# Will this change to a Trainium2 kernel pass its check?

The kernel runs 3 model parts in a row (gptneo, difft, gpt2xl) on the 8 cores of one Trainium2 chip. It is written with Tile and Bass and kept as a source tree under src/, which a build step joins into one file. The check builds it, runs it in the instruction-level simulator with the race detector on, and compares the outputs with a reference. The source before the change passes.

## The change

~~~diff
--- a/src/gpt2xl/qkv.py
+++ b/src/gpt2xl/qkv.py
@@ -1,3 +1,4 @@
+from src.common.evac import evac
 from src.common.matmul import weights_still
 from src.common.norm import blocks, mean_f32, mean_of, norm, spread
 from src.common.types import ALU, BF16, F32
@@ -32,9 +33,9 @@
                 spots = qz[64 * half : 64 * half + 64, pair, :, :].rearrange("p g (i w) -> p g i w", w=34)[:, :, :, half]
                 nc.vector.tensor_copy(out=spots, in_=qT[64 * half : 64 * half + 64, pair, :].rearrange("p (g i) -> p g i", i=GROUP))
         elif what == "k":
-            nc.vector.tensor_scalar(out=kT[:, pair, :, PAST], in0=bank, scalar1=bias, scalar2=None, op0=ALU.add)
+            evac(ctx, kT[:, pair, :, PAST], bank, bias=bias, on="act")
         else:
-            nc.vector.tensor_scalar(out=vT[:, pair, :], in0=bank, scalar1=bias, scalar2=None, op0=ALU.add)
+            evac(ctx, vT[:, pair, :], bank, bias=bias, on="act")
     def weight(k, m):
         col = "qkv".index(m[0]) * QKV + m[1] * 128
         return ctx.xw["qkv"](k)[:, col : col + 128]
--- a/src/schedule.py
+++ b/src/schedule.py
@@ -58,15 +58,15 @@
     x_load.values(c)
 def d_qb(c):
     y0, y1 = Output(c, 0, "g.nat.b", g_config.slots("b"), g_config.D), Output(c, 1, "d.nat.a", d_config.slots("a"), d_config.D)
-    main = chain(d_qkv.qkv(c, "b"), x_qkv.qkv(c), y0.turn(c.arena["g.y.b"], y0.width), lazily(lambda: y1.turn(c.arena["d.y.a"], y1.width)))
-    weave(main, (chain(d_finish.finish(c, "a"), x_qkv.first_norm(c)), 5, 1), (d_attn.attention(c, "b"), 5, 2.5))
+    main = chain(d_qkv.qkv(c, "b"), y0.turn(c.arena["g.y.b"], y0.width), lazily(lambda: y1.turn(c.arena["d.y.a"], y1.width)), x_qkv.qkv(c))
+    weave(main, (chain(d_finish.finish(c, "a"), x_qkv.first_norm(c)), 8, 1), (d_attn.attention(c, "b"), 5, 2.5))
     sent = output.send(c, "y0b", [y0, y1])
     c.stores.append(("y0b", [y0, y1], sent, [token_tiles(c, 0, g_config.CHUNKS["b"], g_config.OWN), token_tiles(c, 1, d_config.CHUNKS["a"], d_config.OWN)]))
 def d_ab(c):
     x_load.weights_o(c)
     d_oproj.project_whole(c, "b")
 def x_a(c):
-    weave(chain(x_attn.attention(c), x_oproj.project(c)), (d_oproj.middle(c, "b"), 4, 2))
+    weave(chain(x_attn.attention(c), x_oproj.project(c)), (d_oproj.middle(c, "b"), 8, 1.5))
 def d_ub(c):
     c.stream.gate(c.ex["d.h1.b"].exchange.got[1])
     x_load.weights2(c)
~~~

## Review

The change moves x_qkv.qkv behind the two turns in d_qb, sends its k and v evacuations to the activation engine through evac, and alters the weave numbers of one side in d_qb and one in x_a. In src/schedule.py, which phases stand before and after d_qb and x_a, and what does each of them emit?

~~~text
$ cat -n src/schedule.py | sed -n '1,80p'
1	from src.common import consts, output
2	from src.common.order import chain, lazily, part, run, weave
3	from src.common.output import Output, token_tiles
4	from src.common.shared import open_exchange
5	from src.difft import attn as d_attn, config as d_config, ffn as d_ffn, finish as d_finish, load as d_load, oproj as d_oproj, qkv as d_qkv
6	from src.gpt2xl import attn as x_attn, config as x_config, ffn as x_ffn, load as x_load, oproj as x_oproj, qkv as x_qkv
7	from src.gptneo import attn as g_attn, config as g_config, ffn as g_ffn, finish as g_finish, load as g_load, oproj as g_oproj, qkv as g_qkv
8	def start(c):
9	    g_load.rows(c)
10	    consts.make(c)
11	    g_load.columns(c)
12	    g_qkv.layer_norm(c)
13	    weights = g_load.weights1(c)
14	    run(part(weights, 4))
15	    g_load.more_columns(c)
16	    d_load.small(c)
17	    c.stream.gate(c.ex["g.h0.a"].exchange.got[1])
18	    run(weights)
19	    x_load.small(c)
20	    c.stream.gate(c.ex["g.h0.b"].exchange.got[1])
21	    c.down = g_load.weights_down(c)
22	    run(g_load.weights2(c), g_load.weights_up(c), part(c.down, 2))
23	def prepare(c):
24	    c.g.turn()
25	    yield True
26	    yield from g_load.residual(c)
27	    yield True
28	    d_load.work(c)
29	    yield True
30	    c.x.turn()
31	def g_qa(c):
32	    weave(g_qkv.qkv(c, "a"), (prepare(c), 4, 1))
33	def g_qb(c):
34	    weave(g_qkv.qkv(c, "b"), (chain(g_attn.attention(c, "a"), g_oproj.project(c, "a")), 1, 0.8))
35	    c.stream.gate(c.ex["g.o.a"].exchange.got[1])
36	    run(c.down)
37	def g_ob(c):
38	    d_load.weights1(c)
39	    weave(g_attn.attention(c, "b"), (g_oproj.middle(c, "a"), 1, 1.3))
40	    g_oproj.project_whole(c, "b")
41	def g_fa(c):
42	    weave(chain(g_ffn.up(c, "a"), g_ffn.down(c, "a")), (g_oproj.middle(c, "b"), 9, 2.5), (g_finish.sums(c, "a"), 28, 4))
43	def g_ub(c):
44	    y = Output(c, 0, "g.nat.a", g_config.slots("a"), g_config.D)
45	    weave(g_ffn.up(c, "b"), (chain(g_finish.finish(c, "a"), y.turn(c.arena["g.y.a"], y.width)), 4, 1), (d_qkv.qkv(c, "a"), 11, 1.2))
46	    c.stream.gate(c.ex["d.h0.a"].exchange.got[1])
47	    d_load.weights2(c)
48	    sent = output.send(c, "y0a", [y])
49	    c.stores = [("y0a", [y], sent, [token_tiles(c, 0, g_config.CHUNKS["a"], g_config.OWN)])]
50	def g_db(c):
51	    x_load.raw_keys(c)
52	    weave(g_ffn.down(c, "b"), (chain(d_attn.attention(c, "a"), d_oproj.project(c, "a")), 1, 0.9), (d_oproj.middle(c, "a"), 13, 1), (g_finish.sums(c, "b"), 13, 3))
53	    output.store(c, *c.stores.pop())
54	def d_fa(c):
55	    weave(chain(x_load.keys(c), d_ffn.up(c, "a"), d_ffn.down(c, "a")), (g_finish.finish(c, "b"), 6, 2))
56	    x_load.weights1(c)
57	    c.stream.gate(c.ex["d.h0.b"].exchange.got[1])
58	    x_load.values(c)
59	def d_qb(c):
60	    y0, y1 = Output(c, 0, "g.nat.b", g_config.slots("b"), g_config.D), Output(c, 1, "d.nat.a", d_config.slots("a"), d_config.D)
61	    main = chain(d_qkv.qkv(c, "b"), x_qkv.qkv(c), y0.turn(c.arena["g.y.b"], y0.width), lazily(lambda: y1.turn(c.arena["d.y.a"], y1.width)))
62	    weave(main, (chain(d_finish.finish(c, "a"), x_qkv.first_norm(c)), 5, 1), (d_attn.attention(c, "b"), 5, 2.5))
63	    sent = output.send(c, "y0b", [y0, y1])
64	    c.stores.append(("y0b", [y0, y1], sent, [token_tiles(c, 0, g_config.CHUNKS["b"], g_config.OWN), token_tiles(c, 1, d_config.CHUNKS["a"], d_config.OWN)]))
65	def d_ab(c):
66	    x_load.weights_o(c)
67	    d_oproj.project_whole(c, "b")
68	def x_a(c):
69	    weave(chain(x_attn.attention(c), x_oproj.project(c)), (d_oproj.middle(c, "b"), 4, 2))
70	def d_ub(c):
71	    c.stream.gate(c.ex["d.h1.b"].exchange.got[1])
72	    x_load.weights2(c)
73	    x_load.weights3(c)
74	    output.store(c, *c.stores.pop())
75	    weave(d_ffn.up(c, "b"), (x_oproj.middle(c), 3, 2))
76	def d_db(c):
77	    d_ffn.down_whole(c, "b")
78	def x_f(c):
79	    x_ffn.open_rows(c)
80	    x_ffn.up(c)
~~~

The change also edits src/gpt2xl/qkv.py. Which tiles does x_qkv.qkv read and write, and on which engines, before the change?

~~~text
$ cat -n src/gpt2xl/qkv.py | sed -n '1,41p'
1	from src.common.matmul import weights_still
2	from src.common.norm import blocks, mean_f32, mean_of, norm, spread
3	from src.common.types import ALU, BF16, F32
4	from src.gpt2xl.config import B, D, EPS, GROUP, KD, OWN, OWNERS, PAST, QKV, SCALE, ZPITCH
5	def first_norm(ctx):
6	    a, nc, n = ctx.arena, ctx.nc, OWN
7	    x3, h = a.new("x.x3", [128, KD, n], BF16), ctx.ex["x.h0"]
8	    nc.gpsimd.memset(x3[:, KD - 1, :], 0.0)
9	    nc.gpsimd.memset(h.own(0)[:, KD - 1, :], 0.0)
10	    odd = a["d.y.a"][:].rearrange("p k (j two) -> p k j two", two=2)[:, :, :, 1]
11	    nc.vector.tensor_copy(out=x3[:, 0:12, :], in_=odd)
12	    nc.vector.tensor_copy(out=x3[0:64, 12, :], in_=odd[0:64, 0, :])
13	    yield from norm(ctx, h, x3, D, n, EPS, ctx.x("g_a"), ctx.x("b_a"), mean_of(ctx, x3, D, n))
14	    yield True
15	    x3b = a.new("x.x3b", [128, KD, n], F32)
16	    nc.vector.tensor_tensor(out=x3b[:], in0=x3[:], in1=spread(ctx.x("b_o"), n), op=ALU.add)
17	    mean_f32(ctx, a.new("x.mean", [128, n], F32)[:], x3b[:], D, n)
18	def sequences(gathered):
19	    rows = dict(blocks(D))
20	    return lambda k: gathered(k)[0 : rows[k], 0:OWNERS, :]
21	def qkv(ctx):
22	    a, nc = ctx.arena, ctx.nc
23	    qT, vT = a.new("x.qT", [128, 2, B], F32), a.new("x.vT", [128, 2, B], F32)
24	    kT, qz = a["x.kT"], a.new("x.qz", [128, 2, 3, ZPITCH], BF16)
25	    nc.vector.memset(qz[:], 0.0)
26	    def done(m, bank):
27	        what, pair = m
28	        bias = ctx.x(f"b_{what}", pair)
29	        if what == "q":
30	            nc.vector.tensor_scalar(out=qT[:, pair, :], in0=bank, scalar1=bias, scalar2=SCALE, op0=ALU.add, op1=ALU.mult)
31	            for half in range(2):
32	                spots = qz[64 * half : 64 * half + 64, pair, :, :].rearrange("p g (i w) -> p g i w", w=34)[:, :, :, half]
33	                nc.vector.tensor_copy(out=spots, in_=qT[64 * half : 64 * half + 64, pair, :].rearrange("p (g i) -> p g i", i=GROUP))
34	        elif what == "k":
35	            nc.vector.tensor_scalar(out=kT[:, pair, :, PAST], in0=bank, scalar1=bias, scalar2=None, op0=ALU.add)
36	        else:
37	            nc.vector.tensor_scalar(out=vT[:, pair, :], in0=bank, scalar1=bias, scalar2=None, op0=ALU.add)
38	    def weight(k, m):
39	        col = "qkv".index(m[0]) * QKV + m[1] * 128
40	        return ctx.xw["qkv"](k)[:, col : col + 128]
41	    yield from weights_still(ctx, [((what, pair), 128) for what in "qkv" for pair in range(2)], range(KD), weight, sequences(ctx.ex["x.h0"]), B, done, unit=24)
~~~

The change calls the helper in src/common/evac.py with on set to act. What instruction does evac emit for that value, and which arguments does it accept?

~~~text
$ cat -n src/common/evac.py | sed -n '1,17p'
1	from src.common.types import ACTF, ALU
2	def evac(ctx, out, in_, scale=None, bias=None, on=None):
3	    nc = ctx.nc
4	    if on is None:
5	        ctx.turn += 1
6	        on = "dve" if ctx.turn % 5 in (1, 3) else "act"
7	    if on == "act":
8	        if scale is None and bias is None:
9	            nc.scalar.copy(out=out, in_=in_)
10	        else:
11	            nc.scalar.activation(out=out, in_=in_, func=ACTF.Identity, bias=0.0 if bias is None else bias, scale=1.0 if scale is None else scale)
12	    elif scale is None and bias is None:
13	        nc.vector.tensor_copy(out=out, in_=in_)
14	    elif bias is None:
15	        nc.vector.tensor_scalar_mul(out=out, in0=in_, scalar1=scale)
16	    else:
17	        nc.vector.tensor_scalar(out=out, in0=in_, scalar1=1.0 if scale is None else scale, scalar2=bias, op0=ALU.mult, op1=ALU.add)
~~~

schedule.py imports chain, weave and lazily from src/common/order.py. How does weave use the two numbers that the change alters, and when does each generator begin?

~~~text
$ cat -n src/common/order.py | sed -n '1,25p'
1	def run(*stages):
2	    for stage in stages:
3	        for _ in stage:
4	            pass
5	def weave(main, *sides):
6	    due = [float(start) for _, start, _ in sides]
7	    open_ = [True] * len(sides)
8	    for unit, _ in enumerate(main, 1):
9	        for n, (stage, _, every) in enumerate(sides):
10	            while open_[n] and unit >= due[n]:
11	                open_[n] = next(stage, None) is not None
12	                due[n] += every
13	    for n, (stage, _, _) in enumerate(sides):
14	        if open_[n]:
15	            run(stage)
16	def chain(*stages):
17	    for stage in stages:
18	        yield from stage
19	def part(stage, units):
20	    for _ in range(units):
21	        if next(stage, None) is None:
22	            return
23	        yield True
24	def lazily(make):
25	    yield from make()
~~~

The order.py lines show weave giving a side its first step at the unit its first number names and further steps spaced by its second number, counted in units of main, with whatever remains run after main. Hazards: y1.turn reading d.y.a before its writer is emitted, x_qkv.qkv meeting x.h0 too early, x.kT engine order. How many units does d_qkv.qkv yield for chunk b?

~~~text
$ cat -n src/difft/qkv.py | sed -n '1,50p'
1	from src.common.evac import evac
2	from src.common.matmul import tokens_still
3	from src.common.transpose import turn
4	from src.common.types import ALU, BF16, F32
5	from src.difft.config import CHUNKS, E, KD, OWN, SCALE, T, VE, tokens
6	def rotate(ctx, g, bank):
7	    nc, trig = ctx.nc, ctx.arena["d.trig"]
8	    view = bank.rearrange("p (h two a) -> p h two a", h=4, two=2)
9	    cos = trig[:, 0, g, :].unsqueeze(1).unsqueeze(1).broadcast_to([128, 4, 2, 48])
10	    sin = trig[:, 1, g, :].unsqueeze(1).broadcast_to([128, 4, 48])
11	    by_cos = ctx.work.tile([128, 4, 2, 48], F32, name="by_cos", tag="by_cos", bufs=1)
12	    by_sin = ctx.work.tile([128, 4, 2, 48], F32, name="by_sin", tag="by_sin", bufs=1)
13	    out = ctx.work.tile([128, 4, 2, 48], BF16, name="turned", tag="turned")
14	    nc.vector.tensor_tensor(out=by_cos[:], in0=view, in1=cos, op=ALU.mult)
15	    nc.vector.tensor_tensor(out=by_sin[:, :, 0, :], in0=view[:, :, 1, :], in1=sin, op=ALU.mult)
16	    nc.vector.tensor_tensor(out=by_sin[:, :, 1, :], in0=view[:, :, 0, :], in1=sin, op=ALU.mult)
17	    nc.vector.tensor_tensor(out=out[:, :, 0, :], in0=by_cos[:, :, 0, :], in1=by_sin[:, :, 0, :], op=ALU.subtract)
18	    nc.vector.tensor_tensor(out=out[:, :, 1, :], in0=by_cos[:, :, 1, :], in1=by_sin[:, :, 1, :], op=ALU.add)
19	    return out[:].rearrange("p h two a -> p h (two a)")
20	def qkv(ctx, c):
21	    a, nc = ctx.arena, ctx.nc
22	    if c == "a":
23	        a.new("d.kT", [E, 2, T], BF16)
24	        a.new("d.v", [128, 4, VE], BF16)
25	    qT = a.new(f"d.qT.{c}", [E, 2, tokens(c)], BF16)
26	    rows = a.new(f"d.h0n.{c}", [128, KD, tokens(c)], BF16)
27	    h0 = ctx.ex[f"d.h0.{c}"]
28	    for p in range(h0.pieces):
29	        (k0, k1), view = h0.span(p), h0.received(p)
30	        for j in range(len(CHUNKS[c])):
31	            out = rows[:, k0:k1, j * 128 : (j + 1) * 128].rearrange("p k (r i) -> p r k i", r=8)
32	            (nc.vector.tensor_copy if (j + p) % 2 else nc.scalar.copy)(out=out, in_=view[:, :, :, j * OWN : (j + 1) * OWN])
33	    turned = []
34	    def turn_last():
35	        j, g, heads = turned.pop()
36	        view = turn(ctx, [heads[:, h, :] for h in range(4)], 128, E)
37	        evac(ctx, qT[:, :, j * 128 : (j + 1) * 128], view[:, 0:2, :], scale=SCALE)
38	        evac(ctx, a["d.kT"][:, :, g * 128 : (g + 1) * 128], view[:, 2:4, :])
39	    for j, g in enumerate(CHUNKS[c]):
40	        def done(col, bank):
41	            if col:
42	                evac(ctx, a["d.v"][:, g, :], bank)
43	            else:
44	                turned.append((j, g, rotate(ctx, g, bank)))
45	        for n, _ in enumerate(tokens_still(ctx, lambda k: rows[:, k, j * 128 : (j + 1) * 128], 128, range(KD), [(0, 2 * VE, "mm"), (2 * VE, VE, "mm")],
46	                                           lambda k, col: ctx.dw["qkv"](k)[:, col : col + (VE if col else 2 * VE)], done)):
47	            if n == 0 and j:
48	                turn_last()
49	            yield True
50	    turn_last()
~~~

Evac with on set to act, given a bias and no scale as in the change, emits nc.scalar.activation with Identity, that bias and scale 1.0. The delayed side of d_qb starts with d_finish.finish. Which steps does src/difft/finish.py yield, and where does it create d.y.a?

~~~text
$ cat -n src/difft/finish.py | sed -n '1,7p'
1	from src.common.types import BF16
2	from src.difft.config import KD, slots
3	def finish(ctx, c):
4	    a, n = ctx.arena, slots(c)
5	    y = a.new(f"d.y.{c}", [128, KD, n], BF16)
6	    yield from ctx.ex[f"d.d.{c}"].sums(y)
7	    ctx.nc.vector.tensor_add(out=y[:], in0=y[:], in1=a[f"d.x1.{c}"][:])
~~~

first_norm reads d.y.a and hands x.h0 to norm. How many steps does norm in src/common/norm.py yield, and on which of them are the exchange writes and sends of x.h0 emitted?

~~~text
$ cat -n src/common/norm.py | sed -n '1,58p'
1	from src.common.rsqrt import rsqrt
2	from src.common.types import ACTF, ALU, AXIS, BF16, F32
3	def blocks(count):
4	    return [(k, min(128, count - 128 * k)) for k in range(-(-count // 128))]
5	def spread(column, n):
6	    return column.unsqueeze(2).broadcast_to([column.shape[0], column.shape[1], n])
7	def over_blocks(row, k):
8	    return row.unsqueeze(1).broadcast_to([row.shape[0], k, row.shape[1]])
9	def column_sums(ctx, x, count, n):
10	    bank = ctx.mm("st")[:, 0:n]
11	    todo = blocks(count)
12	    for k, p in todo:
13	        ctx.nc.tensor.matmul(bank, lhsT=ctx.arena["c.ones16"][0:p, :], rhs=x[0:p, k, :], start=k == 0, stop=k == len(todo) - 1)
14	    return bank
15	def parts(count, k0=0, k1=None):
16	    full, rest = divmod(count, 128)
17	    k1 = full + bool(rest) if k1 is None else k1
18	    return [(128, slice(k0, min(k1, full)))] + ([(rest, slice(full, full + 1))] if rest and k1 > full else [])
19	def rsqrt_of(ctx, sums, count, eps):
20	    return rsqrt(ctx, sums, eps, 1.0 / count)
21	def mean_of(ctx, x16, count, n, plus=None):
22	    mean = ctx.small.tile([128, n], F32, name="mean", tag="mean", bufs=2)
23	    sums = column_sums(ctx, x16, count, n)
24	    if plus is None:
25	        ctx.nc.vector.tensor_scalar_mul(out=mean[:], in0=sums, scalar1=1.0 / count)
26	    else:
27	        ctx.nc.vector.scalar_tensor_tensor(out=mean[:], in0=sums, scalar=1.0 / count, in1=plus, op0=ALU.mult, op1=ALU.add)
28	    return mean
29	def norm(ctx, out, x, count, n, eps, gain, bias=None, mean=None):
30	    nc, k = ctx.nc, -(-count // 128)
31	    c = x
32	    if mean is not None:
33	        c = ctx.sums.tile([128, k, n], F32, name="centred", tag="centred")
34	        for p, ks in parts(count):
35	            nc.vector.tensor_tensor(out=c[0:p, ks, :], in0=x[0:p, ks, :], in1=over_blocks(mean[0:p, :], ks.stop - ks.start), op=ALU.subtract)
36	    sq = ctx.sums.tile([128, k, n], BF16, name="squares", tag="squares")
37	    for p, ks in parts(count):
38	        nc.scalar.activation(out=sq[0:p, ks, :], in_=c[0:p, ks, :], func=ACTF.Square)
39	    yield True
40	    r = rsqrt_of(ctx, column_sums(ctx, sq, count, n), count, eps)
41	    scaled = c if mean is not None else ctx.sums.tile([128, k, n], F32, name="scaled", tag="centred")
42	    for piece in range(out.pieces):
43	        k0, k1 = out.span(piece)
44	        for p, ks in parts(count, k0, k1):
45	            own = out.own(piece)[0:p, ks.start - k0 : ks.stop - k0, :]
46	            part = scaled[0:p, ks, :]
47	            nc.vector.tensor_tensor(out=part, in0=c[0:p, ks, :], in1=over_blocks(r[0:p, :], ks.stop - ks.start), op=ALU.mult)
48	            nc.vector.tensor_tensor(out=own if bias is None else part, in0=part, in1=spread(gain[0:p, ks], n), op=ALU.mult)
49	            if bias is not None:
50	                nc.vector.tensor_tensor(out=own, in0=part, in1=spread(bias[0:p, ks], n), op=ALU.add)
51	        out.send(piece)
52	def mean_f32(ctx, out, x, count, n):
53	    nc = ctx.nc
54	    total = ctx.small.tile([128, n], F32, name="block_sum", tag="block_sum", bufs=2)
55	    nc.vector.tensor_reduce(out=total[:], in_=x.rearrange("p k n -> p n k"), axis=AXIS.X, op=ALU.add)
56	    bank = ctx.mm("st")[:, 0:n]
57	    nc.tensor.matmul(bank, lhsT=ctx.arena["c.ones"][:], rhs=total[:], start=True, stop=True)
58	    nc.vector.tensor_scalar_mul(out=out, in0=bank, scalar1=1.0 / count)
~~~

The main stage of d_qb is built on tokens_still for d_qkv.qkv and on weights_still with unit set to 24 for x_qkv.qkv. Where do they yield, and when do they call done?

~~~text
$ cat -n src/common/matmul.py | sed -n '1,29p'
1	UNIT = 8
2	def weights_still(ctx, outs, ks, weight, moving, n, done, kind="mm", lead=0, pieces=1, unit=UNIT):
3	    count, ks = 0, list(ks)
4	    cut = len(ks) // pieces
5	    groups = [outs[:lead]] * bool(lead) + [[o] for o in outs[lead:]]
6	    for group in groups:
7	        banks = [ctx.mm(kind) for _ in group]
8	        for piece in range(pieces if len(group) > 1 else 1):
9	            part = ks[piece * cut : (piece + 1) * cut] if len(group) > 1 else ks
10	            for (m, rows), bank in zip(group, banks):
11	                for k in part:
12	                    ctx.nc.tensor.matmul(bank[0:rows, 0:n], lhsT=weight(k, m), rhs=moving(k), start=k == ks[0], stop=k == ks[-1])
13	                    count += 1
14	                    if k != ks[-1] and count % unit == 0:
15	                        yield True
16	                if part[-1] == ks[-1]:
17	                    done(m, bank[0:rows, 0:n])
18	                    if count % unit == 0:
19	                        yield True
20	def tokens_still(ctx, tokens, rows, ks, cols, weight, done):
21	    banks = {c: ctx.mm(kind) for c, _, kind in cols}
22	    for i, k in enumerate(ks):
23	        for c, width, _ in cols:
24	            ctx.nc.tensor.matmul(banks[c][0:rows, 0:width], lhsT=tokens(k), rhs=weight(k, c), start=i == 0, stop=i == len(ks) - 1)
25	        if i % 4 == 3 and i < len(ks) - 1:
26	            yield True
27	    for c, width, _ in cols:
28	        done(c, banks[c][0:rows, 0:width])
29	    yield True
~~~

y0.turn and y1.turn now come ahead of x_qkv.qkv, and output.send follows the weave. How many steps does turn yield in src/common/output.py, and which tiles does it use?

~~~text
$ cat -n src/common/output.py | sed -n '1,35p'
1	from src.common import rank0
2	from src.common.evac import evac
3	from src.common.transpose import turn
4	from src.common.types import BF16
5	STRIP = 512
6	class Output:
7	    def __init__(self, ctx, which, name, n, width):
8	        self.ctx, self.which, self.name, self.n, self.width = ctx, which, name, n, width
9	        self.rows = ctx.arena.new(name, [n, width], BF16)
10	        self.recv = ctx.nc.dram_tensor("recv_" + name.replace(".", "_"), [8, n, width], BF16)
11	    def turn(self, y, count):
12	        for d in range(0, count // 128, 4):
13	            blocks = range(d, min(d + 4, count // 128))
14	            bank = turn(self.ctx, [y[:, k, :] for k in blocks], 128, self.n)
15	            evac(self.ctx, self.rows[:, d * 128 : (d + len(blocks)) * 128].rearrange("p (b r) -> p b r", r=128), bank)
16	            yield True
17	        rest = count % 128
18	        if rest:
19	            evac(self.ctx, self.rows[:, count - rest : count], turn(self.ctx, [y[0:rest, count // 128, :]], rest, self.n)[:, 0, :])
20	            yield True
21	    def store(self, pieces, strip):
22	        for own, cores, out in pieces:
23	            for c in range(0, self.width, strip):
24	                cols = slice(c, min(c + strip, self.width))
25	                self.ctx.nc.sync.dma_start(out=out[:, :, cols], in_=self.recv[0:cores, own, cols])
26	def send(ctx, name, outputs):
27	    return rank0.send(ctx.mesh, name, [(o.recv, o.rows[:]) for o in outputs])
28	def store(ctx, name, outputs, arrival, pieces, strip=STRIP):
29	    with ctx.tc.If(ctx.pid == 0):
30	        for o in outputs:
31	            ctx.mesh.await_(ctx.nc.sync, f"{name}_{o.which}_{o.n}", *arrival, o.recv[:, :, :])
32	        for o, p in zip(outputs, pieces):
33	            o.store(p, strip)
34	def token_tiles(ctx, which, tiles, own):
35	    return [(slice(j * own, (j + 1) * own), 8, ctx.outs[which][g * 128 : (g + 1) * 128, :].rearrange("(r i) d -> r i d", r=8)) for j, g in enumerate(tiles)]
~~~

The exchange of x.h0 is reached through ctx.ex, as in the c.ex[...].exchange of schedule.py. In src/common/exchange.py, who increments and who waits on the exchange semaphores, and does reading a gathered tile depend on the order of emission?

~~~text
$ cat -n src/common/exchange.py | sed -n '1,73p'
1	from contextlib import contextmanager
2	from src.common.types import GROUPS
3	STEPS, SENDS = 8, 14
4	class Exchange:
5	    def __init__(self, mesh, name, tiles):
6	        self.mesh, self.name, self.tiles, self.waited, self.arrived, self.got = mesh, name, tiles, False, {}, {}
7	        ctx = mesh.ctx
8	        self.ready = ctx.tc.alloc_semaphore(f"ready_{name}", fresh=True)
9	        with mesh.section(f"open_{name}", [t[:] for t in tiles]):
10	            signal = ctx.nc.gpsimd.remote_sem_update_broadcast(self.ready, mesh.signalled, release=[t[:] for t in tiles], bir_kernel_barrier=GROUPS if mesh.first else None)
11	        self.all_ready = signal.ins.remote_sem_inc()
12	        mesh.signals += signal.ins.local_sem_inc()
13	        mesh.first = False
14	    def _send(self, piece, send, **pattern):
15	        mesh, tile = self.mesh, self.tiles[piece]
16	        arrived = mesh.ctx.tc.alloc_semaphore(f"got_{self.name}_{piece}", fresh=True)
17	        slot = mesh.slot()
18	        local = mesh.sent[slot]
19	        with mesh.section(f"send_{self.name}_{piece}", [tile[:], send]):
20	            if not self.waited:
21	                mesh.ctx.nc.gpsimd.wait_ge(self.ready, self.all_ready)
22	            go = mesh.ctx.nc.gpsimd.remote_dma_broadcast_einops(tile[:], send, arrived, local, **pattern)
23	        self.waited, self.arrived[piece] = True, (arrived, go.ins.remote_sem_inc())
24	        self.got[piece] = self.arrived[piece]
25	        mesh.counts[slot] += go.ins.local_sem_inc()
26	        mesh.flying.append((mesh.phase, f"{self.name}_{piece}", local, mesh.counts[slot], send))
27	    def scatter(self, piece, send):
28	        self._send(piece, send, rearrange="R p S f -> S p R f")
29	    def gather(self, piece, send):
30	        self._send(piece, send, repeat="R p f -> S p R f")
31	    def wait(self, engine, piece):
32	        if piece in self.arrived:
33	            (sem, count), tile = self.arrived.pop(piece), self.tiles[piece][:]
34	            self.mesh.await_(engine, f"{self.name}_{piece}", sem, count, tile)
35	class Mesh:
36	    def __init__(self, ctx):
37	        self.ctx, self.first, self.count, self.phase, self.flying = ctx, True, 0, 0, []
38	        self.signals, self.signalled = 0, ctx.tc.alloc_semaphore("signalled")
39	        self.ring = [ctx.tc.alloc_semaphore(f"step_{i}") for i in range(STEPS)]
40	        self.sent, self.counts, self.sends = [ctx.tc.alloc_semaphore(f"sent_{i}") for i in range(SENDS)], [0] * SENDS, 0
41	    def _step(self):
42	        self.count += 1
43	        return self.ring[self.count % STEPS]
44	    def slot(self):
45	        self.sends += 1
46	        slot = self.sends % SENDS
47	        while any(f[2] is self.sent[slot] for f in self.flying):
48	            self.retire(1)
49	        return slot
50	    @contextmanager
51	    def section(self, name, tensors):
52	        step = self._step()
53	        with self.ctx.tc.tile_critical(name=name, done={(step, 1): tensors}):
54	            yield
55	            self.ctx.nc.gpsimd.nop().then_inc(step, 1)
56	    def await_(self, engine, name, sem, count, tensor):
57	        step = self._step()
58	        with self.ctx.tc.tile_critical(name=f"wait_{name}", done={(step, 1): [tensor]}):
59	            engine.clobber_nop([engine.lower_ap(tensor)])
60	            engine.wait_ge(sem, count).then_inc(step, 1)
61	    def retire(self, count):
62	        for _, name, sem, total, send in self.flying[:count]:
63	            self.await_(self.ctx.nc.gpsimd, f"sent_{name}", sem, total, send)
64	        del self.flying[:count]
65	    def next_phase(self):
66	        self.retire(sum(f[0] < self.phase for f in self.flying))
67	        self.phase += 1
68	    def close(self):
69	        self.retire(len(self.flying))
70	        with self.section("close", []):
71	            self.ctx.nc.gpsimd.wait_ge(self.signalled, self.signals)
72	    def open(self, name, tiles):
73	        return Exchange(self, name.replace(".", "_"), tiles)
~~~

The file src/common/shared.py holds open_exchange, which schedule.py imports. How are the shared exchange buffers opened, and which tiles do they own?

~~~text
$ cat -n src/common/shared.py | sed -n '1,52p'
1	from src.common.types import BF16
2	def _tiles(ctx, name, shape, pieces):
3	    size = 2
4	    for s in shape:
5	        size *= s
6	    return [ctx.arena.piece(name, p * size, [128, *shape], BF16) for p in range(pieces)]
7	class Gathered:
8	    def __init__(self, ctx, send, recv, k, n, pieces):
9	        self.ctx, self.pieces, self.per, self.n = ctx, pieces, k // pieces, n
10	        self.mine = _tiles(ctx, send, (self.per, n), pieces)
11	        self.all = _tiles(ctx, recv, (8, self.per * n), pieces)
12	        self.exchange = ctx.mesh.open(recv, self.all)
13	    def own(self, p):
14	        return self.mine[p]
15	    def span(self, p):
16	        return p * self.per, (p + 1) * self.per
17	    def send(self, p):
18	        self.exchange.gather(p, self.mine[p][:].rearrange("p k n -> p (k n)"))
19	    def received(self, p):
20	        self.exchange.wait(self.ctx.nc.vector, p)
21	        return self.all[p][:].rearrange("p r (k n) -> p r k n", n=self.n)
22	    def __call__(self, k):
23	        self.exchange.wait(self.ctx.nc.tensor, k // self.per)
24	        return self.all[k // self.per][:].rearrange("p r (k n) -> p r k n", n=self.n)[:, :, k % self.per, :]
25	class Summed:
26	    def __init__(self, ctx, send, recv, k, n, pieces):
27	        self.ctx, self.pieces, self.per, self.n = ctx, pieces, k // pieces, n
28	        self.parts = _tiles(ctx, send, (8, self.per, n), pieces)
29	        self.all = _tiles(ctx, recv, (8, self.per * n), pieces)
30	        self.exchange = ctx.mesh.open(recv, self.all)
31	    def out(self, d):
32	        return self.parts[d // self.per][:, :, d % self.per, :]
33	    def piece(self, p):
34	        return range(p * self.per, (p + 1) * self.per), self.parts[p]
35	    def filled(self, d):
36	        if d % self.per == self.per - 1:
37	            p = d // self.per
38	            self.exchange.scatter(p, self.parts[p][:].rearrange("p s d n -> p s (d n)"))
39	    def sums(self, y):
40	        for p in range(self.pieces):
41	            out = y[:, p * self.per : (p + 1) * self.per, :].rearrange("p k n -> p (k n)")
42	            self.exchange.wait(self.ctx.nc.vector, p)
43	            add, recv = self.ctx.nc.vector.tensor_add, self.all[p]
44	            add(out=recv[:, 0:4, :], in0=recv[:, 0:4, :], in1=recv[:, 4:8, :])
45	            add(out=recv[:, 0:2, :], in0=recv[:, 0:2, :], in1=recv[:, 2:4, :])
46	            add(out=out, in0=recv[:, 0, :], in1=recv[:, 1, :])
47	            if p < self.pieces - 1:
48	                yield True
49	KINDS = {"tokens": Gathered, "sums": Summed}
50	def open_exchange(ctx, name):
51	    kind, *plan = ctx.plans[name]
52	    ctx.ex[name] = KINDS[kind](ctx, *plan)
~~~

Exchange.wait is skipped when a piece is not yet in arrived, so order of emission decides; first_norm sends x.h0 after one yield and finish creates d.y.a on its first step. In src/difft/config.py, what are KD, D, CHUNKS and the pieces of d.d.a?

~~~text
$ cat -n src/difft/config.py | sed -n '1,57p'
1	T, D, HID, E, VE = 512, 1536, 512, 96, 192
2	KD, KF = D // 128, HID // 128
3	EPS, SCALE, OUT_SCALE, LAM0 = 1e-5, 0.102062073, 0.4, 0.6
4	CHUNKS = {"a": (0,), "b": (1, 2, 3)}
5	OWN = 16
6	def tokens(c):
7	    return 128 * len(CHUNKS[c])
8	def slots(c):
9	    return OWN * len(CHUNKS[c])
10	def first_slot(c):
11	    return OWN if c == "a" else 0
12	_AT = {"a": dict(rd0="d.fa", h01="g.db", o1="d.fa", dn1="d.qb", mid1="d.fa", h0="g.ub", qkv="g.ub", att="g.db", o="g.db", mid="g.db", up="d.fa", dn="d.fa", fin="d.qb", out="d.qb", out1="d.ab"),
13	       "b": dict(rd0="d.ub", h01="d.qb", o1="x.a", dn1="x.f", mid1="d.ub", h0="d.fa", qkv="d.qb", att="d.qb", o="d.ab", mid="x.a", up="d.ub", dn="d.db", fin="x.f", out="end", out1="end")}
14	def _per_chunk(name, size, first, last):
15	    return {f"d.{name}.{c}": (size(c), _AT[c].get(first, first), _AT[c].get(last, last)) for c in CHUNKS}
16	BUFFERS = {
17	    "d.wqkv": (KD * 576 * 2, "g.ob", "d.qb"),
18	    "d.wo": (2 * D * 2, "g.ob", "d.ab"),
19	    "d.wgu": (KD * 2 * HID * 2, "g.ub", "d.ub"),
20	    "d.wdn": (KF * D * 2, "g.ub", "d.db"),
21	    "d.cols": (24 * 4, "g.qa", "x.a"),
22	    "d.cols.rows": (256, "load", "g.qa"),
23	    "d.raw": (768 + 384, "load", "g.qa"),
24	    "d.trig": (4 * 2 * 48 * 2, "load", "d.qb"),
25	    "d.gh": (VE * 4, "g.qa", "d.ab"),
26	    "d.cut": (4, "g.qa", "d.ab"),
27	    "d.kT": (2 * T * 2, "g.ub", "d.ab"),
28	    "d.v": (4 * VE * 2, "g.ub", "d.ab"),
29	    **_per_chunk("h0s", lambda c: KD * slots(c) * 2, "h0", "h01"),
30	    **_per_chunk("h0", lambda c: KD * tokens(c) * 2, "h0", "qkv"),
31	    **_per_chunk("h0n", lambda c: KD * tokens(c) * 2, "qkv", "qkv"),
32	    **_per_chunk("qT", lambda c: 2 * tokens(c) * 2, "qkv", "att"),
33	    **_per_chunk("mixT", lambda c: 2 * tokens(c) * 2, "att", "o"),
34	    **_per_chunk("so", lambda c: KD * tokens(c) * 2, "o", "o1"),
35	    **_per_chunk("ro", lambda c: KD * tokens(c) * 2, "o", "mid"),
36	    **_per_chunk("yo", lambda c: KD * slots(c) * 2, "mid", "mid"),
37	    **_per_chunk("x1", lambda c: KD * slots(c) * 4, "mid", "fin"),
38	    **_per_chunk("hs", lambda c: KD * slots(c) * 2, "mid", "mid1"),
39	    **_per_chunk("hag", lambda c: KD * tokens(c) * 2, "mid", "up"),
40	    **_per_chunk("hid", lambda c: KF * tokens(c) * 2, "up", "dn"),
41	    **_per_chunk("sd", lambda c: KD * tokens(c) * 2, "rd0", "dn1"),
42	    **_per_chunk("rd", lambda c: KD * tokens(c) * 2, "rd0", "fin"),
43	    **_per_chunk("y", lambda c: KD * slots(c) * 2, "fin", "end"),
44	    **_per_chunk("nat", lambda c: D * 2, "out", "out1"),
45	}
46	EXCHANGES = {}
47	for _c in CHUNKS:
48	    EXCHANGES[f"d.h0.{_c}"] = ("tokens", f"d.h0s.{_c}", f"d.h0.{_c}", KD, slots(_c), 2)
49	    EXCHANGES[f"d.o.{_c}"] = ("sums", f"d.so.{_c}", f"d.ro.{_c}", KD, slots(_c), 2)
50	    EXCHANGES[f"d.h1.{_c}"] = ("tokens", f"d.hs.{_c}", f"d.hag.{_c}", KD, slots(_c), 2)
51	    EXCHANGES[f"d.d.{_c}"] = ("sums", f"d.sd.{_c}", f"d.rd.{_c}", KD, slots(_c), 2)
52	_ALL = ("core_a", "core_b", "hbm")
53	SHARDS = {
54	    **{f"difft_w_{n}": (None, _ALL) for n in ("q", "k", "v", "mgate", "mup")},
55	    "difft_w_o": (_ALL, None),
56	    "difft_w_mdown": (_ALL, None),
57	}
~~~

The config gives units: nine of d_qkv.qkv (three chunks, three yields each) and three of y1.turn (1536/512), and d.y.a is made at unit 8. Tile's handling of dependencies into tile_critical was not read and stays open. Does the changed kernel pass the check?

## Verdict

1. The change emits both turns before x_qkv.qkv, starts finish/first_norm at unit 8, moves k and v evacuations to the activation engine, and delays d_oproj.middle.
2. d.y.a: d_qkv gives 3 x 3 = 9 units, y1.turn 1536/512 = 3. finish runs at units 8 and 9 (finish.py 5-7); y1.turn starts after the 9 units of d_qkv and those of y0.turn, lazily. Closed.
3. x.h0: norm sends at unit 10; x_qkv starts after the 9 units of d_qkv and those of both turns, 3 of them y1.turn's, so Exchange.wait finds the piece in arrived (exchange.py 31-34). Closed.
4. Activation: Identity with the bias column computes the same sum. How Tile orders the activation evacuations before a tile_critical was not read: open, weighed as likely covered, since it is the same tile tracking.
5. The risk that weighs most is d.y.a, and it comes out safe.

Forecast: passes.

## The check

~~~text
tile_stack_gptneo_difft_gpt2xl.py: 40 modules, 1501 lines
Relative error of output 0 in the simulator: 4.757e-03
Relative error of output 1 in the simulator: 6.747e-03
Relative error of output 2 in the simulator: 8.115e-03
1 passed
~~~

## What the pass rests on

The check passed with relative errors 4.757e-03, 6.747e-03 and 8.115e-03. The moved turns leave d.y.a the least room: finish ends at unit 9 and y1.turn starts after unit 13. With finish begun at unit 13, does the first turn of d.y.a take values that lack the residual, and which output shows it?

Safety rests on the emission order of finish.py line 7, which adds d.x1.a to d.y.a, before y1.turn reads d.y.a. Start 8 puts that add at unit 9. With start 13, unit 13 creates d.y.a and writes blocks 0 to 5 (half of KD 12), unit 14 first turns blocks 0 to 3, and the add follows. Those 4 x 128 = 512 columns of the 128 tokens of chunk a should leave without the residual. x.h0 would be sent at unit 15, still before x_qkv.qkv starts after unit 16.

~~~diff
--- a/src/schedule.py
+++ b/src/schedule.py
@@ -59,7 +59,7 @@
 def d_qb(c):
     y0, y1 = Output(c, 0, "g.nat.b", g_config.slots("b"), g_config.D), Output(c, 1, "d.nat.a", d_config.slots("a"), d_config.D)
     main = chain(d_qkv.qkv(c, "b"), y0.turn(c.arena["g.y.b"], y0.width), lazily(lambda: y1.turn(c.arena["d.y.a"], y1.width)), x_qkv.qkv(c))
-    weave(main, (chain(d_finish.finish(c, "a"), x_qkv.first_norm(c)), 8, 1), (d_attn.attention(c, "b"), 5, 2.5))
+    weave(main, (chain(d_finish.finish(c, "a"), x_qkv.first_norm(c)), 13, 1), (d_attn.attention(c, "b"), 5, 2.5))
     sent = output.send(c, "y0b", [y0, y1])
     c.stores.append(("y0b", [y0, y1], sent, [token_tiles(c, 0, g_config.CHUNKS["b"], g_config.OWN), token_tiles(c, 1, d_config.CHUNKS["a"], d_config.OWN)]))
 def d_ab(c):
~~~

Likely wrong values: the build and the run should finish with no race or bad read reported, output 1 should exceed the tolerance because part of chunk a lacks d.x1.a, and outputs 0 and 2 should stay near 4.757e-03 and 8.115e-03.

~~~text
tile_stack_gptneo_difft_gpt2xl.py: 40 modules, 1501 lines
Relative error of output 0 in the simulator: 4.757e-03
Relative error of output 1 in the simulator: 2.670e-01
Relative error of output 2 in the simulator: 8.115e-03
E   AssertionError: relative error 2.669844e-01 > 2e-2 in output 1
E   assert 0.26698443045085557 < 0.02
1 failed
~~~

## Why

In src/schedule.py the changed d_qb starts d_finish.finish at unit 8, so the residual add into d.y.a (src/difft/finish.py line 7) is emitted at unit 9. y1.turn, which reads d.y.a, starts after the nine units of d_qkv.qkv and those of y0.turn. With the start at 13 the add moved to unit 14, behind the first turn of d.y.a: output 1 rose from 6.747e-03 to 2.670e-01, while outputs 0 and 2 kept their errors. Neither run isolates the activation-engine evacuations of x.kT and x.vT or the later d_oproj.middle. In the source before the change and in the version that passed, the add to d.y.a was emitted before its first turn; in the run that failed, one turn was emitted ahead of the add.

Read before the verdict: src/schedule.py:1-80, src/gpt2xl/qkv.py:1-41, src/common/evac.py:1-17, src/common/order.py:1-25, src/difft/qkv.py:1-50, src/difft/finish.py:1-7, src/common/norm.py:1-58, src/common/matmul.py:1-29, src/common/output.py:1-35, src/common/exchange.py:1-73, src/common/shared.py:1-52, src/difft/config.py:1-57.
